# Will this change to a Trainium2 kernel pass its check?

The kernel runs 3 model parts in a row (switch, bloom560, glmedge) on the 8 cores of one Trainium2 chip. It is written with Tile and Bass and kept as a source tree under src/, which a build step joins into one file. The check builds it, runs it in the instruction-level simulator with the race detector on, and compares the outputs with a reference. The source before the change passes.

## The change

~~~diff
--- a/src/common/columns.py
+++ b/src/common/columns.py
@@ -20,11 +20,12 @@
 def put(k, out, at, rows, x, m=128):
     return k.nc.tensor.matmul(out[0:m, at : at + rows], x, k.a.ident[0:rows, 0:rows], start=True, stop=True)
 def turn_sixes(k, out):
-    a, v = k.a, k.nc.vector
     for i in range(6):
-        last = put(k, out, 4 * i, 4, a.six[0:4, i:768:6])
-    k.pe.wait(v, k.pe(last))
-    return k.dve(v.tensor_copy(a.colv[:, 0:EXT], out[:, 0:EXT]))
+        last = put(k, out, 4 * i, 4, k.a.six[0:4, i:768:6])
+    return k.pe(last)
+def copy_sixes(k, out, tick):
+    k.pe.wait(k.nc.vector, tick)
+    return k.dve(k.nc.vector.tensor_copy(k.a.colv[:, 0:EXT], out[:, 0:EXT]))
 def turn_rest(k, out):
     a = k.a
     for i in range(6):
--- a/src/schedule.py
+++ b/src/schedule.py
@@ -14,9 +14,8 @@
         switch.dispatch(k)
         exchange(k, [(a.sent_in[:], a.sent[:])], rearrange=ROWS, sizes=dict(j=16))
         switch.expert(k)
-        flag = read_flag(k)
         exchange(k, [(a.back_in[:], a.back[:])], rearrange=ROWS, sizes=dict(j=16))
-        fallback(k, flag)
+        fallback(k, read_flag(k))
         bloom.begin(k)
         halves = enumerate((a.zall2_0, a.zall2_1))
         exchange(k, [(out[:].rearrange("p r k t -> p r (k t)"), a.z2t[:, c, :, :].rearrange("p k t -> p (k t)")) for c, out in halves], repeat="R p f -> S p R f")
--- a/src/switch/sections.py
+++ b/src/switch/sections.py
@@ -20,7 +20,7 @@
         nc.scalar.preload_act_table_set(LN_EXP)
         first = constants.begin(k)
         k.pool.wait(nc.tensor, first)
-        warm(k, 3, 8)
+        warm(k, 3, 12)
         got_i = k.load_index()
         got_x = front.load_x(k, 0, 2) | front.load_x(k, 2, 2) | front.load_x(k, 4, 4)
         got_w = qkv.load_w(k)
@@ -34,32 +34,29 @@
             if i % 2:
                 x.rstd(i // 2)
         nc.tensor.wait_ge(*got_s)
-        gain = columns.turn_sixes(k, a.bank(1))
-        warm(k, 3, 3)
+        sixes = columns.turn_sixes(k, a.bank(1))
         for i in range(4):
             x.scale(i)
             if i % 2:
                 x.turn(i // 2)
+        gain = columns.copy_sixes(k, a.bank(1), sixes)
         got_b = load.load_bias(k)
         load.load_out_projection(k)
         load.load_own_tokens(k)
         route.load_gates(k)
         load.load_expert(k, "gate")
         load.load_expert(k, "up")
-        x.square(4)
-        x.square(6)
         for engine in (nc.scalar, nc.vector):
             k.dve.wait(engine, gain)
-        landed(nc.tensor, *got_r)
-        rest_turned = columns.turn_rest(k, a.bank(1))
-        x.out(0, 1)
-        x.out(0, 0)
-        x.out(0, 2)
+        for b in (1, 0, 2):
+            x.out(0, b)
         k.pool.wait(nc.tensor, got_w[qkv.K])
         first_k = qkv.project(k, qkv.K, 0, x)
-        x.square(5)
+        k.pool.wait(nc.tensor, got_w[qkv.Q])
+        first_q = qkv.project(k, qkv.Q, 0, x)
+        for i in range(4, 8):
+            x.square(i)
         x.rstd(2)
-        x.square(7)
         x.rstd(3)
         for i in range(4, 8):
             x.scale(i)
@@ -70,16 +67,16 @@
         late = constants.build(k)
         zeros = k.pool(nc.gpsimd.memset(a.mix1[:], 0.0))
         bloom_load.load_qkv(k, prepare.zero(k))
-        k.pool.wait(nc.tensor, got_w[qkv.Q])
-        first_q = qkv.project(k, qkv.Q, 0, x)
         keys = [qkv.keys(k, 0, first_k, on_act=True)]
-        columns.copy_rest(k, a.bank(1), rest_turned)
+        queries = qkv.queries(k, 0, first_q, on_act=True)
         for b in range(3):
             x.out(1, b)
         second_k = qkv.project(k, qkv.K, 1, x)
-        queries = qkv.queries(k, 0, first_q, on_act=True)
+        landed(nc.tensor, *got_r)
+        rest_turned = columns.turn_rest(k, a.bank(7))
         k.pool.wait(nc.vector, first)
         own = qkv.own(k, 0, queries)
+        columns.copy_rest(k, a.bank(7), rest_turned)
         k.pool.wait(nc.tensor, got_w[qkv.V])
         keys[0][0].wait(nc.tensor, keys[0][1])
         first_v = qkv.project_v(k, 0, x, range(4))
~~~

## Review

The change moves the gain copy, the rest turns and the second projection around in src/switch/sections.py, and moves the flag read in src/schedule.py. What follows qkv.own in that section, and which sections follow it?

~~~text
$ cat -n src/switch/sections.py | sed -n '80,159p'
80	        queries = qkv.queries(k, 0, first_q, on_act=True)
81	        k.pool.wait(nc.vector, first)
82	        own = qkv.own(k, 0, queries)
83	        k.pool.wait(nc.tensor, got_w[qkv.V])
84	        keys[0][0].wait(nc.tensor, keys[0][1])
85	        first_v = qkv.project_v(k, 0, x, range(4))
86	        keys.append(qkv.keys(k, 1, second_k, on_act=True))
87	        first_v = qkv.values(k, 0, first_v, ones)
88	        for ticket in got_b:
89	            nc.vector.wait_ge(*ticket)
90	        attention.Attention(k, x, ones, {0: [*keys, (k.dve, own)], 1: [(k.act, first_v)]}, (late, zeros)).run()
91	def dispatch(k):
92	    a = k.a
93	    with section(
94	        k, "switch_dispatch",
95	        pe="ps ident selg compact xo got1 wo1 sel h1 zeros below mown owner mine ones split blocks nrowb",
96	        act="ps zeros junk_s rr h1",
97	        dve="ps gown mown rank sel pos16 selg gall mall sums mine owner split nrow nrowb cnt row16 val compact count comb expand h1 rr",
98	    ):
99	        rest(k, "mix1")
100	        bloom_load.load_up(k, (0, 1))
101	        route.masks(k)
102	        route.sender(k)
103	        outproj.begin(k)
104	        touch(k, pe="wo1", act="sent", dve="h1", bank=6, spare=5)
105	        warm(k, 6, 2)
106	        outproj.select(k, outproj.project(k))
107	        finished(k, k.act, "sent")
108	        finished(k, k.dve, "sent")
109	        resume(k)
110	        warm(k, 6, 10)
111	        route.gated(k)
112	        route.turn(k, route.receiver(k))
113	def expert(k):
114	    nc, a = k.nc, k.a
115	    with section(
116	        k, "switch_experts",
117	        pe="ps sent_in compact hc w_e_gate w_e_up hid1 w_e_down expand eo zeros",
118	        act="ps zeros colv hc relu1 eo back wraw2 wqkv2",
119	        dve="ps colv cnt ncmax flag hc relu1 hid1 eo back alibi2 wqkv2 wext2",
120	        pool="hid1 alibi2",
121	    ):
122	        touch(k, pe="compact", act="hc relu1", dve="hid1", spare=5)
123	        warm(k, 6, 2)
124	        tail = k.pool(nc.gpsimd.memset(a.hid1[:, :, experts.SLOTS :], 0.0))
125	        got_down = load.load_expert(k, "down")
126	        bloom_load.load_out_projection(k)
127	        bloom_load.load_up(k, (3, 4, 5))
128	        ready = experts.compaction(k)
129	        aside = chain(prepare.alongside(k), route.overflow(k))
130	        hid = experts.gate_up(k, ready, aside)
131	        for _ in aside:
132	            pass
133	        experts.expand(k, hid, experts.down(k, hid, tail, got_down))
~~~

The diff splits turn_sixes in src/common/columns.py into a turn and a copy, and the new order uses bank 7 for the rest. What do turn_rest and copy_rest read, write and wait for, and which columns of a bank do they take?

~~~text
$ cat -n src/common/columns.py | sed -n '1,60p'
1	from src.common.arena import BF
2	from src.common.stream import bunch
3	SIXES, EIGHTS = ("bloom560_g_a", "bloom560_b_a", "switch_g_m", "switch_g_a"), ("bloom560_g_m", "bloom560_b_m", "glmedge_g_m", "glmedge_g_m")
4	EXT, EIGHT, SLOPE = 24, 36, 68
5	QUADS, ROWS = "bloom560_b_up", ("bloom560_b_q", "bloom560_b_k", "bloom560_b_v")
6	AT = {QUADS: 0} | {name: 32 + i for i, name in enumerate(ROWS)}
7	NT = 32 + len(ROWS)
8	def load_sixes(k):
9	    vec = {name: k.ins[name][:] for name in SIXES}
10	    return bunch(k, [(k.a.six, k.a.six[i : i + 1, 0 : vec[name].shape[0]], vec[name].unsqueeze(0)) for i, name in enumerate(SIXES)])
11	def load_rest(k):
12	    a, st, ins = k.a, k.stream, k.ins
13	    got = [st.load(a.eight, a.eight[i : i + 1, :], ins[name][:].unsqueeze(0)) for i, name in enumerate(EIGHTS[:2])]
14	    got.append(st.load(a.eight, a.eight[2:4, :], ins["glmedge_g_m"][:].rearrange("(h f) -> h f", h=2)))
15	    got.append(st.load(a.sloperow, a.sloperow[0:1, :], ins["bloom560_slope"][:].unsqueeze(0)))
16	    for i, name in enumerate(ROWS):
17	        st.load(a.vrows, a.vrows[i : i + 1, :], ins[name][:].unsqueeze(0))
18	    st.load(a.vquads, a.vquads[0:8, :], ins[QUADS][:].rearrange("(c f) -> c f", c=8))
19	    return got
20	def put(k, out, at, rows, x, m=128):
21	    return k.nc.tensor.matmul(out[0:m, at : at + rows], x, k.a.ident[0:rows, 0:rows], start=True, stop=True)
22	def turn_sixes(k, out):
23	    a, v = k.a, k.nc.vector
24	    for i in range(6):
25	        last = put(k, out, 4 * i, 4, a.six[0:4, i:768:6])
26	    k.pe.wait(v, k.pe(last))
27	    return k.dve(v.tensor_copy(a.colv[:, 0:EXT], out[:, 0:EXT]))
28	def turn_rest(k, out):
29	    a = k.a
30	    for i in range(6):
31	        put(k, out, EXT + 2 * i, 2, a.six[0:2, 768 + i : 768 + i + 6 * 42 + 1 : 6], 43)
32	    for i in range(8):
33	        put(k, out, EIGHT + 4 * i, 4, a.eight[0:4, i::8])
34	    return k.pe(k.nc.tensor.matmul(out[:, SLOPE : SLOPE + 2], a.ones[0:1, :], a.sloperow[0:1, :], start=True, stop=True))
35	def copy_rest(k, out, tick):
36	    a, v = k.a, k.nc.vector
37	    k.pe.wait(v, tick)
38	    v.tensor_copy(a.colv[0:43, EXT:EIGHT], out[0:43, EXT:EIGHT])
39	    v.tensor_copy(a.bx2[0:43, :], out[0:43, EXT + 1 : EIGHT : 2])
40	    v.tensor_copy(a.ba2[:], a.colv[:, 1:EXT:4])
41	    return k.dve(v.tensor_copy(a.colv[:, EIGHT:], out[:, EIGHT : SLOPE + 2]))
42	def six(a, name, i):
43	    at = 4 * i + SIXES.index(name)
44	    return a.colv[:, at : at + 1]
45	def ext(a, name, i):
46	    at = EXT + 2 * i + SIXES.index(name)
47	    return a.colv[0:43, at : at + 1]
48	def eight(a, name, i, half=0):
49	    at = EIGHT + 4 * i + EIGHTS.index(name) + half
50	    return a.colv[:, at : at + 1]
51	def slope(a, head):
52	    return a.colv[:, SLOPE + head : SLOPE + head + 1]
53	def turn(k, out):
54	    a, t, n, out = k.a, k.nc.tensor, len(ROWS), out.bitcast(BF)
55	    for i in range(4):
56	        t.transpose(out[:, 8 * i : 8 * i + 8], a.vquads[0:8, i::4], a.ident[0:8, 0:8])
57	    return t.transpose(out[:, 32:NT], a.vrows[0:n, :], a.ident[0:n, 0:n])
58	def turned(a, name, i=0):
59	    return a.cols[:, AT[name] + i : AT[name] + i + 1]
~~~

The new order runs both projections before the squares of tiles 4 to 7. Which banks do project, keys, queries, own and project_v in src/switch/qkv.py use, and which waits do they set?

~~~text
$ cat -n src/switch/qkv.py | sed -n '1,80p'
1	import concourse.bass as bass
2	from src.common.kernel import ACTF
3	from src.switch.config import KT
4	Q, K, V = range(3)
5	def natural(half):
6	    return half.rearrange("p (i t q) -> p t q i", i=4, q=32)
7	def tiles(half, back=False):
8	    x = half.rearrange("p (t u) -> p t u", t=4)
9	    return (x[:, :, ::-1] if back else x).rearrange("p t (q i) -> p t q i", i=4)
10	def load_w(k):
11	    a, ins = k.a, k.ins
12	    return {m: k.stream.load(a.w_raw, a.w_raw[:, m, :, :], ins[f"switch_w_{'qkv'[m]}"][:, :].rearrange("(p k) c -> p k c", p=128)) for m in (K, Q, V)}
13	def own_first(k, got, half):
14	    g, w, ticks = k.nc.gpsimd, k.a.w_raw, {}
15	    for m in (K, Q, V):
16	        g.wait_ge(*got[m])
17	        ticks[m] = k.pool(g.tensor_copy(w[:, m, :, 0:64], w[:, m, :, bass.ds(half * 128, 64)]))
18	    return ticks
19	def heads(k, m, t):
20	    return k.a.w_raw[:, m, t, 0:128]
21	def project(k, m, n, tokens):
22	    nc, a = k.nc, k.a
23	    for t in range(KT):
24	        tokens.wait(nc.tensor, "out", n, t)
25	        last = nc.tensor.matmul(a.bank({Q: 6, K: 2}[m] + n), heads(k, m, t), a.h1t[:, t, 512 * n : 512 * n + 512], start=t == 0, stop=t == KT - 1)
26	    return k.pe(last)
27	def keys(k, n, projected, on_act):
28	    nc, out, in_ = k.nc, tiles(k.a.k1[:, 512 * n : 512 * n + 512]), natural(k.a.bank(2 + n))
29	    eng, c, copy = (nc.scalar, k.act, nc.scalar.copy) if on_act else (nc.vector, k.dve, nc.vector.tensor_copy)
30	    k.pe.wait(eng, projected)
31	    return c, c(copy(out, in_))
32	def queries(k, n, projected, on_act):
33	    nc, out, in_ = k.nc, tiles(k.a.qf1[:, 512 * n : 512 * n + 512], back=True), natural(k.a.bank(6 + n))
34	    eng, c = (nc.scalar, k.act) if on_act else (nc.vector, k.dve)
35	    k.pe.wait(eng, projected)
36	    return c, c(eng.activation(out, in_, ACTF.Copy, scale=0.125) if on_act else eng.tensor_scalar_mul(out, in_, 0.125))
37	def own(k, n, ready):
38	    cols = slice(512 * n, 512 * n + 512)
39	    ready[0].wait(k.nc.vector, ready[1])
40	    return k.dve(k.nc.vector.tensor_scalar_mul(k.a.qa1[:, cols], k.a.qf1[:, cols], k.a.side[:, 0:1]))
41	def shared(k):
42	    return k.dve(k.nc.vector.tensor_scalar_mul(k.a.qb1[:], k.a.qf1[:, bass.ds(k.half * 512, 512)], k.a.side[:, 1:2]))
43	VALUES = (2, 5)
44	def project_v(k, n, tokens, parts):
45	    nc, a = k.nc, k.a
46	    for i in parts:
47	        at = 512 * n + 128 * i
48	        for t in range(KT):
49	            tokens.wait(nc.tensor, "out", n, t)
50	            last = nc.tensor.matmul(a.bank(VALUES[n])[:, 128 * i : 128 * i + 128], a.h1t[:, t, at : at + 128], heads(k, V, t), start=t == 0, stop=t == KT - 1)
51	    return k.pe(last)
52	def values(k, n, projected, ones):
53	    a, s = k.a, k.nc.scalar
54	    k.pe.wait(s, projected)
55	    k.pool.wait(s, ones)
56	    return k.act(s.copy(a.v1[:, 4 * n : 4 * n + 4, :, 0:64], a.bank(VALUES[n]).rearrange("p (i h c) -> p i h c", i=4, h=2)))
~~~

Line 25 of src/switch/qkv.py puts Q with n = 1 in bank 6 + 1 = 7, the bank that turn_rest would now use, and copy_rest now follows qkv.own on the vector engine. What in src/switch/attention.py next writes bank 7, and does its wait cover copy_rest?

~~~text
$ cat -n src/switch/attention.py | sed -n '1,80p'
1	import concourse.bass as bass
2	from src.common.softmax import Units, spread
3	from src.switch import qkv
4	class Attention(Units):
5	    units = [(0, i, 1024) for i in range(8)] + [(1, i, 1024) for i in range(4)]
6	    on_dve = (1, 3, 5, 7, 9)
7	    def __init__(self, k, tokens, ones, ready, late):
8	        super().__init__(k)
9	        self.late = late
10	        a = k.a
11	        self.key, self.v = a.k1, a.v1
12	        self.s, self.p, self.pt, self.nat, self.negm, self.rec, self.back = a.s1, a.p1, a.pt1, a.nat1, a.negm1, a.rec1, a.flip
13	        self.tokens, self.ones, self.ready = tokens, ones, ready
14	    def first_v(self):
15	        qkv.project_v(self.k, 1, self.tokens, range(2))
16	    def second_v(self):
17	        self.v1 = qkv.values(self.k, 1, qkv.project_v(self.k, 1, self.tokens, range(2, 4)), self.ones)
18	    def second_q(self):
19	        k = self.k
20	        tick = qkv.queries(k, 1, qkv.project(k, qkv.Q, 1, self.tokens), on_act=False)
21	        self.ready[4] = [(k.dve, qkv.own(k, 1, tick))]
22	    def shared_q(self):
23	        self.ready[8] = [(self.k.dve, qkv.shared(self.k))]
24	    def score(self, u):
25	        for counter, tick in self.ready.get(u, ()):
26	            counter.wait(self.k.nc.tensor, tick)
27	        super().score(u)
28	    def turn(self, u, *only):
29	        if u == 1:
30	            self.k.act.wait(self.k.nc.tensor, self.v1)
31	        super().turn(u, *only)
32	    def mix(self, u):
33	        if u == 0:
34	            self.k.act.wait(self.k.nc.tensor, self.v1)
35	        super().mix(u)
36	    def send(self, first, n, on_act=False):
37	        for engine, tick in zip((self.k.nc.tensor, self.k.nc.vector, self.k.nc.scalar), (*self.late, self.late[1])):
38	            self.k.pool.wait(engine, tick)
39	        super().send(first, n, on_act)
40	    def q(self, head, tile):
41	        return (self.k.a.qb1 if head else self.k.a.qa1)[:, 128 * tile : 128 * tile + 128]
42	    def bias(self, head, tile, n):
43	        table, at = (self.k.a.bias_b, 128 * (3 - tile)) if head else (self.k.a.bias_a, 128 * (7 - tile))
44	        return table[:, at : at + n]
45	    def weights(self, p, j):
46	        return p[:, 512 * (j // 4) + j % 4 : 512 * (j // 4) + 512 : 4]
47	    def sent(self, g, i, n, turned, on_act):
48	        k = self.k
49	        if g < 2:
50	            return spread(k.a.mix1[0:64, :, 64 * g : 64 * g + 64], i, n, turned)
51	        half = k.half_s if on_act else k.half
52	        return spread(Shifted(k.a.mix1[64:128, :, :], half * 64), i, n, turned)
53	    def run(self):
54	        super().run({
55	            (1, "score"): self.first_v, (2, "score"): self.second_v, (3, "score"): self.second_q, (6, "mix"): self.shared_q,
56	        })
57	class Shifted:
58	    def __init__(self, tile, at):
59	        self.tile, self.at = tile, at
60	    def __getitem__(self, key):
61	        rows, receivers, columns = key
62	        return self.tile[rows, receivers, bass.ds(self.at + columns.start, columns.stop - columns.start)]
63	    def rearrange(self, pattern, **sizes):
64	        return self.tile[:, :, bass.ds(self.at, 64)].rearrange(pattern, **sizes)
~~~

The hazards are a bank 7 overwrite before copy_rest, readers of colv, bx2 or ba2 that relied on own or an earlier tick, and the later flag read. Which lines in src touch ba2, bx2, colv or the columns helpers?

~~~text
$ grep -rnE '\bba2\b|\bbx2\b|colv|columns\.|\bext\(|\beight\(|\bslope\(|\bsix\(' src
src/bloom560/sections.py:25:        pe="ps ident vrows vquads wraw2 ba2 wext2 bx2 wqkv2 zall2_0 zall2_1 vt2 qa2 qb2 k2 p2 pt2 v2 nat2 zeros",
src/bloom560/sections.py:47:        dve="w3u colv",
src/bloom560/plan.py:20:        ("colv", [70], F32), ("ba2", [6], BF), ("bx2", [6], BF), ("negm2", [16], F32), ("rec2", [8], F32), ("bias2", [4], F32), ("st2", [4, 6], F32), ("mv2", [2], F32), ("shift2", [1], F32), end=A0 + 48_160,
src/bloom560/outproj.py:47:            out, g, b = a.h3t[:, t, :], eight(a, "bloom560_g_m", t), eight(a, "bloom560_b_m", t)
src/bloom560/prepare.py:18:    dve.wait(v, dve(v.tensor_scalar_mul(a.alibi2[:, 0, :], ints, columns.slope(a, 0))))
src/bloom560/prepare.py:20:    scaled = dve(v.tensor_scalar_mul(a.alibi2[:, 1, :], ints, columns.slope(a, 1)))
src/bloom560/prepare.py:32:            dve(v.scalar_tensor_tensor(out, a.wext2[0:43, :, t - 1, :], columns.ext(a, "bloom560_g_a", t - 1), out, op0=ALU.mult, op1=ALU.add))
src/bloom560/prepare.py:34:            scaled = act(s.activation(a.wqkv2[:, t, :, :], a.wraw2[:, :, t, :], ACTF.Copy, scale=columns.six(a, "bloom560_g_a", t)))
src/bloom560/prepare.py:38:    pe.wait(v, pe(columns.turn(k, a.bank(7))))
src/bloom560/prepare.py:39:    cols = dve(v.tensor_copy(a.cols[:], a.bank(7).bitcast(BF)[:, 0 : columns.NT]))
src/bloom560/prepare.py:45:            nc.tensor.matmul(out, a.wraw2[:, m, t, :], a.ba2[:, t : t + 1], start=t == 0, stop=False)
src/bloom560/prepare.py:47:            last = nc.tensor.matmul(out, a.wext2[0:43, m, t, :], a.bx2[0:43, t : t + 1], start=False, stop=t == KIN - 1)
src/bloom560/prepare.py:50:    at = columns.AT["bloom560_b_q"]
src/switch/experts.py:16:            scale = six(a, "switch_g_m", t)
src/switch/fallback.py:13:        nc.vector.tensor_scalar_mul(a.ft[:, t, :], turned[:, 128 * t : 128 * t + 128], six(a, "switch_g_m", t))
src/switch/sections.py:15:        act="ps x1all junk_s r1 colv h1t qf1 k1 v1 s1 negm1 p1 pt1 mix1",
src/switch/sections.py:16:        dve="ps counti row16 colv ba2 bx2 x1all junk_v r1 h1t side k1 qf1 qa1 qb1 bias_a bias_b s1 negm1 pt1 rec1 nat1 mix1",
src/switch/sections.py:19:        got_s = columns.load_sixes(k)
src/switch/sections.py:27:        got_r = columns.load_rest(k)
src/switch/sections.py:37:        gain = columns.turn_sixes(k, a.bank(1))
src/switch/sections.py:54:        rest_turned = columns.turn_rest(k, a.bank(1))
src/switch/sections.py:76:        columns.copy_rest(k, a.bank(1), rest_turned)
src/switch/sections.py:118:        act="ps zeros colv hc relu1 eo back wraw2 wqkv2",
src/switch/sections.py:119:        dve="ps colv cnt ncmax flag hc relu1 hid1 eo back alibi2 wqkv2 wext2",
src/switch/front.py:54:            out, in_, g = a.h1t[:, c, 512 * n : 512 * n + 512], a.bank(TURNED[b], dtype=BF)[:, 512 * (c % 2) :][:, 0:512], six(a, "switch_g_a", c)
src/switch/attention.py:62:        return self.tile[rows, receivers, bass.ds(self.at + columns.start, columns.stop - columns.start)]
src/common/columns.py:27:    return k.dve(v.tensor_copy(a.colv[:, 0:EXT], out[:, 0:EXT]))
src/common/columns.py:38:    v.tensor_copy(a.colv[0:43, EXT:EIGHT], out[0:43, EXT:EIGHT])
src/common/columns.py:39:    v.tensor_copy(a.bx2[0:43, :], out[0:43, EXT + 1 : EIGHT : 2])
src/common/columns.py:40:    v.tensor_copy(a.ba2[:], a.colv[:, 1:EXT:4])
src/common/columns.py:41:    return k.dve(v.tensor_copy(a.colv[:, EIGHT:], out[:, EIGHT : SLOPE + 2]))
src/common/columns.py:42:def six(a, name, i):
src/common/columns.py:44:    return a.colv[:, at : at + 1]
src/common/columns.py:45:def ext(a, name, i):
src/common/columns.py:47:    return a.colv[0:43, at : at + 1]
src/common/columns.py:48:def eight(a, name, i, half=0):
src/common/columns.py:50:    return a.colv[:, at : at + 1]
src/common/columns.py:51:def slope(a, head):
src/common/columns.py:52:    return a.colv[:, SLOPE + head : SLOPE + head + 1]
src/glmedge/mlp.py:15:        self.ticks[name] = [k.act(s.activation(w[:, 0, t, :], w[:, 0, t, :], ACTF.Copy, scale=eight(k.a, "glmedge_g_m", t))) for t in range(KT)]
(41 lines in all)
~~~

The diff moves read_flag to after the exchange of back in src/schedule.py. Which lines in src define read_flag, fallback and the flag tile, and who writes and loads it?

~~~text
$ grep -rnE flag src
src/switch/fallback.py:38:def read_flag(k):
src/switch/fallback.py:39:    return k.nc.values_load(k.a.flag[0:1, 0:1], min_val=0, max_val=1)
src/switch/fallback.py:40:def fallback(k, flag):
src/switch/fallback.py:41:    with k.tc.If(flag != 0, preferred_fallthrough_block=False):
src/switch/sections.py:119:        dve="ps colv cnt ncmax flag hc relu1 hid1 eo back alibi2 wqkv2 wext2",
src/switch/route.py:64:    dve(v.tensor_copy(a.flag[0:1, 0:1], one(10)))
src/switch/plan.py:44:    ("rank", [8], F32), ("val", [2, 2], F32), ("nrow", [2], F32), ("nrowb", [2], BF), ("cnt", [64], F32), ("selg", [2, 128], BF), ("ncmax", [12], F32), ("flag", [2], I32), end=WU2 + 65_536,
src/schedule.py:5:from src.switch.fallback import fallback, read_flag
src/schedule.py:17:        flag = read_flag(k)
src/schedule.py:19:        fallback(k, flag)
~~~

The diff shows one context of src/schedule.py. What does its whole sequence do around the flag read, the exchange and the fallback?

~~~text
$ cat -n src/schedule.py | sed -n '1,60p'
1	from src.bloom560 import sections as bloom
2	from src.common.exchange import Blocks, Rows, exchange, on_rank0
3	from src.glmedge import sections as glm
4	from src.switch import sections as switch
5	from src.switch.fallback import fallback, read_flag
6	HEADS, ROWS = "R p S t -> S p R t", "R (S j) a f -> S (R j) a f"
7	def run(k):
8	    a = k.a
9	    y0, y1 = Rows(k, a.y0b, k.outs[0]), Rows(k, a.y1b, k.outs[1])
10	    y2 = Blocks(k, [(a.y2_0, a.y2all_0, slice(0, 1024)), (a.y2_1, a.y2all_1, slice(1024, 2048))], k.outs[2])
11	    with k.tc.manual_schedule():
12	        switch.attend(k)
13	        exchange(k, [(a.got1[:], a.mix1[:])], rearrange=HEADS)
14	        switch.dispatch(k)
15	        exchange(k, [(a.sent_in[:], a.sent[:])], rearrange=ROWS, sizes=dict(j=16))
16	        switch.expert(k)
17	        flag = read_flag(k)
18	        exchange(k, [(a.back_in[:], a.back[:])], rearrange=ROWS, sizes=dict(j=16))
19	        fallback(k, flag)
20	        bloom.begin(k)
21	        halves = enumerate((a.zall2_0, a.zall2_1))
22	        exchange(k, [(out[:].rearrange("p r k t -> p r (k t)"), a.z2t[:, c, :, :].rearrange("p k t -> p (k t)")) for c, out in halves], repeat="R p f -> S p R f")
23	        bloom.attend(k)
24	        y0.own()
25	        exchange(k, [(a.got2[:], a.mix2[:])], rearrange=HEADS)
26	        y0.send()
27	        bloom.feed(k)
28	        exchange(k, [(a.x4n[:], a.z4[1:32:2, :])], repeat="R j f -> S (R j) f")
29	        y1.send()
30	        glm.feed(k)
31	        on_rank0(k, lambda: (y0.store(), y1.own(), y1.store()))
32	        parts = [(a.parts3_0[:], a.part3_0[:]), (a.parts3_1[:], a.part3_1[:])]
33	        exchange(k, parts, lambda: (glm.finish(k), y2.own()), y2.moves(), rearrange="R (S j) f -> S (R j) f", sizes=dict(j=16))
34	        on_rank0(k, y2.store)
~~~

The flag tile is written at src/switch/route.py line 64 and stands in src/switch/plan.py line 44, in a stack with end=WU2 + 65_536. Its placement needs the bloom tiles too, since WU2 may be shared. Which bloom tiles can lie over the bytes of flag while back_in is being exchanged?

~~~text
$ cat -n src/bloom560/plan.py | sed -n '1,70p'
1	from src.common.arena import A0, BF, F32, W0, WD2, WO2, WQ2, WU2, stack
2	PLAN = {
3	    **{f"wd2_{c}": (WD2 + 8192 * c, [4, 1024], BF) for c in range(8)},
4	    **{f"wu2_{c}": (WU2 + 8192 * c, [4096], BF) for c in range(8)},
5	    **stack(WO2, ("wo2", [8, 1024], BF)),
6	    **stack(WQ2, ("wraw2", [3, 6, 128], BF), ("wqkv2", [6, 3, 128], BF), end=A0),
7	    **stack(WU2 + 16_384, ("wext2", [3, 6, 128], BF), end=WU2 + 21_504),
8	    **stack(W0 + 40_960, ("s2", [2, 1024], F32), ("p2", [2, 1024], BF), ("pt2", [2, 1024], BF), end=W0 + 57_344),
9	    **stack(W0 + 57_344, ("alibi2", [2, 1024], F32), end=WU2),
10	    **stack(
11	        A0,
12	        ("y0b", [768], BF), ("z2", [768], BF), ("z2t", [2, 6, 64], BF), ("qa2", [1024], BF), ("qb2", [1024], BF), ("k2", [1024], BF),
13	        ("vt2", [1024], BF), ("v2", [8, 2, 65], BF), ("nat2", [4, 64], BF), end=A0 + 22_016,
14	    ),
15	    **stack(A0 + 22_016, ("zall2_0", [8, 6, 64], BF), ("zall2_1", [8, 6, 64], BF), ("mix2", [8, 128], BF), ("got2", [8, 128], BF)),
16	    **stack(A0 + 22_016, ("hid2", [32, 128], BF), ("h3t", [8, 128], BF), ("z3", [1024], BF)),
17	    **stack(A0 + 38_944, ("y1b", [1024], BF), ("brow2", [2, 1024], BF), end=A0 + 45_088),
18	    **stack(
19	        A0 + 47_136,
20	        ("colv", [70], F32), ("ba2", [6], BF), ("bx2", [6], BF), ("negm2", [16], F32), ("rec2", [8], F32), ("bias2", [4], F32), ("st2", [4, 6], F32), ("mv2", [2], F32), ("shift2", [1], F32), end=A0 + 48_160,
21	    ),
22	}
~~~

flag lies in the wu2_7 span of src/bloom560/plan.py. The exchange now stands between the write of flag and its read. What does exchange in src/common/exchange.py do, and to which tiles?

~~~text
$ cat -n src/common/exchange.py | sed -n '1,80p'
1	from concourse import mybir
2	from concourse.replica_groups import get_cc_xor_peer_info
3	from src.common.arena import BF
4	from src.common.kernel import CORES
5	def exchange(k, parts, then=None, moves=(), **pattern):
6	    n, sent = len(parts), k.nc.gpsimd.remote_dma_broadcast_local_sem_inc * len(parts)
7	    outs = [out for out, _ in parts] + [every for _, every, _ in moves]
8	    with k.tc.collective(replica_groups=CORES, shared_outs=outs, sems=n + 1 + len(moves)) as cc:
9	        for (out, in_), sem in zip(parts, cc.sems):
10	            inc = cc.remote_dma_broadcast_einops(out, in_, remote_sem=sem, local_sem=cc.sems[n], **pattern)
11	            cc.wait_inc(sem, inc, acquire=[out])
12	        cc.wait_inc(cc.sems[n], sent, acquire_for_writing=[in_ for _, in_ in parts], block_collective=True)
13	        if then:
14	            then()
15	            send_to_rank0(k, cc, moves, cc.sems[n + 1 :])
16	def on_rank0(k, work):
17	    for arm in k.tc.SwitchCoreId([mybir.EngineType.SP], n=128):
18	        if arm.logical % 8 == 0:
19	            work()
20	def to_rank0(k, moves):
21	    with k.tc.collective(replica_groups=CORES, shared_outs=[every for _, every, _ in moves], sems=len(moves), stream=moves[0][0].tensor.name) as cc:
22	        send_to_rank0(k, cc, moves, cc.sems, barrier=True)
23	def send_to_rank0(k, cc, moves, sems, barrier=False):
24	    for arm in k.tc.SwitchCoreId([mybir.EngineType.Pool], n=128):
25	        rank = arm.logical % 8
26	        if rank:
27	            peer = get_cc_xor_peer_info(arm.logical, rank, node_id_4=arm.node_id_4)
28	            route = dict(pid=peer.peer_pid, routing_id=peer.peer_routing_id, dma_engine_mask=peer.peer_dma_mask)
29	            for (part, _, place), sem in zip(moves, sems):
30	                cc.remote_dma(place(rank), part, remote_sem=sem, **route)
31	            continue
32	        if barrier:
33	            cc.wait_entry_barrier(synchronizes=[])
34	        masks = [get_cc_xor_peer_info(arm.logical ^ r, r, node_id_4=arm.node_id_4).peer_dma_mask for r in range(1, 8)]
35	        for (_, every, _), sem in zip(moves, sems):
36	            cc.wait_inc(sem, sum(mask.bit_count() for mask in masks), acquire=[every])
37	class Rows:
38	    def __init__(self, k, tile, out):
39	        self.k, self.tile = k, tile
40	        self.every = k.nc.dram_tensor(f"{tile.name}_all", [8, 128, tile.shape[1]], BF)
41	        self.rows = out[:, :].rearrange("(b r j) f -> b r j f", b=4, r=8)
42	    def own(self):
43	        self.k.nc.sync.dma_start(out=self.rows[:, 0, :, :], in_=self.tile[:])
44	    def send(self):
45	        to_rank0(self.k, [(self.tile[:], self.every[:, :, :], lambda rank: self.every[rank, :, :])])
46	    def store(self):
47	        pieces = lambda rows: rows.rearrange("r j f -> r (j f)").rearrange("r (c e) -> c r e", e=2048)
48	        for b in range(4):
49	            self.k.nc.sync.dma_start(out=pieces(self.rows[b, 1:, :, :]), in_=pieces(self.every[1:, 32 * b : 32 * b + 32, :]))
50	class Blocks:
51	    def __init__(self, k, tiles, out):
52	        self.k, self.tiles, self.out = k, tiles, out
53	    def own(self):
54	        for tile, _, cols in self.tiles:
55	            self.k.nc.scalar.dma_start(out=self.out[0:16, cols], in_=tile[0:16, :])
56	    def moves(self):
57	        place = lambda every: lambda rank: every[16 * rank : 16 * rank + 16, :]
58	        return [(tile[0:16, :], every[:, :], place(every)) for tile, every, _ in self.tiles]
59	    def store(self):
60	        for _, every, cols in self.tiles:
61	            self.k.nc.sync.dma_start(out=self.out[16:, cols], in_=every[16:, :])
~~~

The attention lines show second_q writing bank 7 from a score hook: Attention.run passes hooks (3, "score") for second_q to Units. Which waits does src/common/softmax.py set for scores, and which banks does it use?

~~~text
$ cat -n src/common/softmax.py | sed -n '1,80p'
1	from src.common.arena import BF
2	from src.common.kernel import ACTF, ALU
3	from src.common.warm import warm
4	COLUMNS = (slice(0, 65), slice(65, 130))
5	def spread(half, i, n, turned):
6	    if n == 4:
7	        return [(half.rearrange("p s (b j) -> p b s j", b=2), turned.rearrange("p (b s j) -> p b s j", b=2, s=8))]
8	    pairs, at = [], 0
9	    while n:
10	        m, b, s = 2 - i % 2 if n > 1 else 1, i // 2, 4 * (i % 2)
11	        pairs.append((half[:, s : s + 4 * m, 32 * b : 32 * b + 32], turned[:, at : at + 128 * m].rearrange("p (s j) -> p s j", j=32)))
12	        i, n, at = i + m, n - m, at + 128 * m
13	    return pairs
14	class Units:
15	    key = v = s = p = pt = nat = negm = rec = back = None
16	    units = on_dve = ()
17	    def __init__(self, k):
18	        self.k, self.t, self.last = k, {}, len(self.units) - 1
19	    def wait(self, engine, *key):
20	        counter, tick = self.t[key]
21	        counter.wait(engine, tick)
22	    def place(self, u):
23	        return self.units[u][1] % 4
24	    def mixed(self, u):
25	        return (6 + u // 4 % 2 if u < self.last else 7 - u // 4 % 2), self.place(u)
26	    def halves(self, u):
27	        n = self.units[u][2] // 128
28	        mid = (n + 1) // 2 if u == self.last else n
29	        return [(i, lo, hi, bank) for i, lo, hi, bank in ((0, 0, mid, 4 + u % 2), (1, mid, n, 0)) if lo < hi]
30	    def score(self, u):
31	        k, nc, (head, tile, n) = self.k, self.k.nc, self.units[u]
32	        if u >= 2:
33	            self.wait(nc.tensor, "max", u - 2)
34	        out = k.a.bank(2 * (u % 2), 2)
35	        for x in range(0, n, 512):
36	            last = nc.tensor.matmul(out[:, x : min(n, x + 512)], self.q(head, tile), self.key[:, x : min(n, x + 512)], start=True, stop=True)
37	        self.t["score", u] = k.pe, k.pe(last)
38	    def maximum(self, u):
39	        k, v, (head, tile, n) = self.k, self.k.nc.vector, self.units[u]
40	        self.wait(v, "score", u)
41	        if u >= 2:
42	            self.wait(v, "exp", u - 2, 0)
43	        self.t["max", u] = k.dve, k.dve(v.tensor_tensor_reduce(
44	            out=self.s[:, u % 2, 0:n], in0=k.a.bank(2 * (u % 2), 2)[:, 0:n], in1=self.bias(head, tile, n), scale=-1.0, scalar=3.0e38,
45	            op0=ALU.add, op1=ALU.min, accum_out=self.negm[:, u : u + 1],
46	        ))
47	    def exp(self, u):
48	        k, s = self.k, self.k.nc.scalar
49	        self.wait(s, "max", u)
50	        if u >= 2:
51	            self.wait(s, "turn", u - 2, 0)
52	        for i, lo, hi, _ in self.halves(u):
53	            x = slice(128 * lo, 128 * hi)
54	            self.t["exp", u, i] = k.act, k.act(s.activation(self.p[:, u % 2, x], self.s[:, u % 2, x], ACTF.Exp, bias=self.negm[:, u : u + 1], scale=-1.0))
55	    def turn(self, u, only=slice(None)):
56	        k, nc = self.k, self.k.nc
57	        for i, lo, hi, bank in self.halves(u)[only]:
58	            self.wait(nc.tensor, "exp", u, i)
59	            if u >= 2:
60	                self.wait(nc.tensor, *(("max", u - 1) if i else ("copy", u - 2, 0)))
61	            for j in range(lo, hi):
62	                last = nc.tensor.transpose(k.a.bank(bank, dtype=BF)[:, 128 * (j - lo) : 128 * (j - lo) + 128], self.weights(self.p[:, u % 2, :], j), k.a.ident[:])
63	            self.t["turn", u, i] = k.pe, k.pe(last)
64	    def copy(self, u):
65	        k, nc = self.k, self.k.nc
66	        on_dve = u in self.on_dve or u == self.last
67	        eng, c, copy = (nc.vector, k.dve, nc.vector.tensor_copy) if on_dve else (nc.scalar, k.act, nc.scalar.copy)
68	        for i, lo, hi, bank in self.halves(u):
69	            self.wait(eng, "turn", u, i)
70	            if u >= 2 and not i:
71	                self.wait(eng, "mix", u - 2)
72	            self.t["copy", u, i] = c, c(copy(self.pt[:, u % 2, 128 * lo : 128 * hi], k.a.bank(bank, dtype=BF)[:, 0 : 128 * (hi - lo)]))
73	    def mix(self, u):
74	        k, nc, (bank, place), taken = self.k, self.k.nc, self.mixed(u), COLUMNS[self.units[u][0]]
75	        if u % 4 == 0 and u >= 8:
76	            self.wait(nc.tensor, "sent", u - 8)
77	        if u == self.last:
78	            self.wait(nc.tensor, "sent", u - 7)
79	        out, v, n = k.a.bank(bank)[:, 128 * place : 128 * place + 65], self.v[:].rearrange("p j h e -> p j (h e)"), self.units[u][2] // 128
80	        for i, lo, hi, _ in self.halves(u):
~~~

By these lines score(2) waits for max(0) on the vector engine, and lines 24 to 25 and 73 to 79 of src/common/softmax.py put the output of mix in banks 6 and 7. In which order does run issue score, the hooks, mix and turn, so that second_q at (3, "score") falls after which vector wait?

~~~text
$ cat -n src/common/softmax.py | sed -n '80,150p'
80	        for i, lo, hi, _ in self.halves(u):
81	            self.wait(nc.tensor, "copy", u, i)
82	            for j in range(lo, hi):
83	                last = nc.tensor.matmul(out, self.pt[:, u % 2, 128 * j : 128 * j + 128], v[:, j, taken], start=j == 0, stop=j == n - 1)
84	        self.t["mix", u] = k.pe, k.pe(last)
85	    def places(self, first, n):
86	        lo = min(self.mixed(u)[1] for u in range(first, first + n))
87	        return slice(lo, lo + n)
88	    def normalize(self, first, n):
89	        k, v, at = self.k, self.k.nc.vector, self.places(first, n)
90	        out = k.a.bank(self.mixed(first)[0]).rearrange("p (u e) -> p u e", u=4)[:, at, :]
91	        self.wait(v, "mix", first + n - 1)
92	        k.dve.wait(v, k.dve(v.reciprocal(self.rec[:, at], out[:, :, 64])))
93	        self.t["nat", first] = k.dve, k.dve(v.tensor_tensor(self.nat[:, at, :], out[:, :, 0:64], self.rec[:, at].unsqueeze(2).broadcast_to([128, n, 64]), op=ALU.mult))
94	    def send(self, first, n, on_act=False):
95	        k, nc, at, head = self.k, self.k.nc, self.places(first, n), self.units[first][0]
96	        self.wait(nc.tensor, "nat", first)
97	        turned = k.a.bank(self.mixed(first)[0], dtype=BF)[0:64, 0:512]
98	        for u in range(at.start, at.stop):
99	            last = nc.tensor.transpose(turned[:, 128 * u : 128 * u + 128], self.nat[:, u, :], self.back[:])
100	        eng, c = (nc.scalar, k.act) if on_act else (nc.vector, k.dve)
101	        k.pe.wait(eng, k.pe(last))
102	        for out, in_ in self.sent(first // 4, at.start, n, turned[:, 128 * at.start : 128 * at.stop], on_act):
103	            last = self.deliver(eng, head, out, in_, on_act)
104	        self.t["sent", first] = c, c(last)
105	    def deliver(self, eng, head, out, in_, on_act):
106	        return eng.copy(out, in_) if on_act else eng.tensor_copy(out, in_)
107	    def run(self, beside):
108	        n = self.last + 1
109	        for step in range(n):
110	            at = lambda place: beside[step, place]() if (step, place) in beside else None
111	            self.score(step)
112	            self.maximum(step)
113	            if step >= 1:
114	                self.exp(step - 1)
115	            at("score")
116	            if step >= 2:
117	                self.turn(step - 2)
118	                self.copy(step - 2)
119	            at("turn")
120	            if step >= 3:
121	                self.mix(step - 3)
122	            at("mix")
123	            if step % 4 == 3 and step >= 7:
124	                self.normalize(step - 7, 4)
125	            if step % 4 == 0 and step >= 8:
126	                self.send(step - 8, 4)
127	        self.exp(n - 1)
128	        self.turn(n - 2)
129	        self.copy(n - 2)
130	        self.turn(n - 1, slice(0, 1))
131	        self.mix(n - 3)
132	        self.turn(n - 1, slice(1, 2))
133	        self.copy(n - 1)
134	        warm(self.k, 1, 1)
135	        self.send(n - 8, 4, on_act=True)
136	        self.mix(n - 2)
137	        self.normalize(n - 4, 3)
138	        self.mix(n - 1)
139	        self.send(n - 4, 3, on_act=True)
140	        self.normalize(n - 1, 1)
141	        self.send(n - 1, 1)
142	        warm(self.k, 1, 5)
~~~

The hook order answers the bank 7 question: score(3) waits max(1) before second_q runs, after copy_rest. The wu2_7 span over flag stays open: which loads does src/bloom560/sections.py issue in begin, right after the fallback?

~~~text
$ cat -n src/bloom560/sections.py | sed -n '1,62p'
1	from src.bloom560 import attention, front, load, mlp, outproj, prepare
2	from src.common.kernel import ACTF
3	from src.common.norm import LN_EXP
4	from src.common.order import finished, section
5	from src.common.stream import rest
6	from src.common.warm import touch, warm
7	from src.glmedge import front as glm_front
8	from src.glmedge import load as glm_load
9	from src.glmedge import mlp as glm_mlp
10	from src.switch import combine
11	def begin(k):
12	    with section(
13	        k, "bloom_norm",
14	        pe="ps comb back_in ident z2 zeros",
15	        act="ps zeros y0b mv2 z2t",
16	        dve="ps y0b st2 mv2 z2",
17	    ):
18	        touch(k, pe="comb", act="z2t", dve="y0b z2")
19	        k.act.wait(k.nc.scalar, k.act(k.nc.scalar.activation(k.a.y0b[:, 767:768], k.a.zeros[:, 0:1], ACTF.Copy)))
20	        front.norm(k, *combine.combine(k))
21	        finished(k, k.dve, "z2t")
22	def attend(k):
23	    with section(
24	        k, "bloom_attention",
25	        pe="ps ident vrows vquads wraw2 ba2 wext2 bx2 wqkv2 zall2_0 zall2_1 vt2 qa2 qb2 k2 p2 pt2 v2 nat2 zeros",
26	        act="ps zeros bias2 qa2 vt2 v2 s2 negm2 p2 pt2 mix2",
27	        dve="ps cols bias2 qa2 qb2 k2 v2 alibi2 negm2 s2 pt2 rec2 nat2 mix2",
28	        pool="strip3",
29	    ):
30	        glm_front.constants(k)
31	        touch(k, pe="wqkv2", act="qa2 vt2 v2 p2", dve="k2 qb2 s2 mix2")
32	        biases = prepare.biases(k)
33	        warm(k, 3, 14)
34	        rest(k, "z2t")
35	        load.load_up(k, (6,))
36	        k.dve.wait(k.nc.sync, biases)
37	        load.load_up(k, (2, 7))
38	        load.load_row_biases(k)
39	        load.load_down(k, range(4))
40	        attention.attention(k, biases)
41	def feed(k):
42	    nc = k.nc
43	    with section(
44	        k, "bloom_mlp",
45	        pe="ps zeros ones brow2 ident y0b got2 wo2 z3 h3t hid2 y1b " + " ".join(f"wd2_{i}" for i in range(8)),
46	        act="ps zeros mv2 shift2 z3 h3t hid2 cols r3 gate3",
47	        dve="w3u colv",
48	    ):
49	        touch(k, pe="wo2 wu2_0 wu2_3 wu2_6 wu2_2 wu2_7 wd2_0 wd2_1", act="hid2", dve="z3 h3t")
50	        rest(k, "mix2")
51	        late = load.load_down(k, range(4, 8))
52	        outproj.begin(k)
53	        warm(k, 2, 4)
54	        ticks = outproj.project(k)
55	        k.pe.wait(nc.sync, ticks[-1])
56	        loaded = glm_load.load_gate_up(k)
57	        ready = outproj.norm(k, ticks)
58	        glm_front.own_rows(k)
59	        finished(k, k.dve, "own3")
60	        gelu = mlp.up(k, ready)
61	        finished(k, k.pe, *(f"wu2_{i}" for i in range(8)))
62	        k.pe.wait(nc.sync, k.pe.n)
~~~

src/bloom560/sections.py loads wu2_7 in bloom.attend (line 37), after begin and after the fallback. In the exchange flag is neither source nor destination. Tile's placement of values_load after the exchange was not read in the Rust part, so that point is likely rather than proved. Does the changed kernel pass?

## Verdict

1. The change delays the gain copy, projects Q early, puts the rest turns in bank 7, copies them after own, and reads flag after the exchange.
2. Bank 7: Q with n = 1 writes it (qkv.py 25). Before, the rest lay in bank 1, copied before own, on which score(0) waits. Now score(2) waits max(0) and score(3) waits max(1) (softmax.py 33), vector ticks after copy_rest, and second_q follows score(3) (softmax.py 111 to 115). Closed.
3. Bank 1: copy_sixes precedes own on the vector engine; score(0) waits for own. Readers of colv in this section wait for gain; copy_rest writes columns from 24 on, while six reads below 24. Closed.
4. Bank 6: own waits for queries, score(0) for own, so mix(0) comes later. Closed.
5. Flag weighs most: wu2_7 covers it but is loaded in bloom.attend, after the fallback. The exchange names only back and back_in. Tile's wait for the register load is likely kept; its Rust part was not read.

Forecast: passes.

## The check

~~~text
tile_stack_switch_bloom560_glmedge.py: 40 modules, 1778 lines
Relative error of output 0 in the simulator: 4.142e-03
Relative error of output 1 in the simulator: 6.884e-03
Relative error of output 2 in the simulator: 8.045e-03
1 passed
~~~

## What the pass rests on

The check passed on the changed kernel. Bank 7 now rests on second_q standing after score(2), which waits for max(0). Where in lib/concourse are the race detector's classes named?

~~~text
$ grep -rnE 'RaceCondition|happens.before|vector clock|race_detect' lib/concourse
(library or docs, not printed)
~~~

The place of second_q is set in src/switch/attention.py, and src/switch/sections.py now holds the changed order. Does the changed text put copy_rest after own and before Attention.run with no tensor-engine wait on its tick?

~~~text
$ cat -n src/switch/sections.py | sed -n '62,90p'
62	            x.scale(i)
63	            if i % 2:
64	                x.turn(i // 2)
65	        k.dve.wait(nc.gpsimd, k.dve.n)
66	        ones = k.pool(nc.gpsimd.memset(a.v1[:, :, :, 64:65], 1.0))
67	        late = constants.build(k)
68	        zeros = k.pool(nc.gpsimd.memset(a.mix1[:], 0.0))
69	        bloom_load.load_qkv(k, prepare.zero(k))
70	        keys = [qkv.keys(k, 0, first_k, on_act=True)]
71	        queries = qkv.queries(k, 0, first_q, on_act=True)
72	        for b in range(3):
73	            x.out(1, b)
74	        second_k = qkv.project(k, qkv.K, 1, x)
75	        landed(nc.tensor, *got_r)
76	        rest_turned = columns.turn_rest(k, a.bank(7))
77	        k.pool.wait(nc.vector, first)
78	        own = qkv.own(k, 0, queries)
79	        columns.copy_rest(k, a.bank(7), rest_turned)
80	        k.pool.wait(nc.tensor, got_w[qkv.V])
81	        keys[0][0].wait(nc.tensor, keys[0][1])
82	        first_v = qkv.project_v(k, 0, x, range(4))
83	        keys.append(qkv.keys(k, 1, second_k, on_act=True))
84	        first_v = qkv.values(k, 0, first_v, ones)
85	        for ticket in got_b:
86	            nc.vector.wait_ge(*ticket)
87	        attention.Attention(k, x, ones, {0: [*keys, (k.dve, own)], 1: [(k.act, first_v)]}, (late, zeros)).run()
88	def dispatch(k):
89	    a = k.a
90	    with section(
~~~

Lines 75 to 87 show copy_rest after own and before Attention.run, with no tensor-engine wait on its tick. The grep showed race classes in lib/concourse/race_detector.pyi, lines 41 to 54, but not the ordering rule. What does that file name, and what is PsumBankConflict?

~~~text
$ cat -n lib/concourse/race_detector.pyi | sed -n '1,75p'
(library or docs, not printed)
~~~

The stub race_detector.pyi names clocks and describes PsumBankConflict as unordered uses of a PSUM bank by two engines in the same quadrant of 32 partitions, or writes to it by matmuls of different row tiles; its Rust code was not read. Moving second_q to the hook of step 0 leaves score(0)'s waits for keys and own, and own precedes copy_rest. Does the check report an unordered use of bank 7?

The change rests on second_q running late: project for Q with n = 1 overwrites bank 7, and the tensor engine has by then waited for max(0) and max(1), which follow copy_rest on the vector engine. At the hook of step 0 the tensor engine has waited for own at most, which now stands ahead of copy_rest. The matmuls of project then write bank 7 while copy_rest may still read it, with nothing ordering the two engines, so the race detector should stop the run.

~~~diff
--- a/src/switch/attention.py
+++ b/src/switch/attention.py
@@ -52,7 +52,7 @@
         return spread(Shifted(k.a.mix1[64:128, :, :], half * 64), i, n, turned)
     def run(self):
         super().run({
-            (1, "score"): self.first_v, (2, "score"): self.second_v, (3, "score"): self.second_q, (6, "mix"): self.shared_q,
+            (1, "score"): self.first_v, (2, "score"): self.second_v, (0, "score"): self.second_q, (6, "mix"): self.shared_q,
         })
 class Shifted:
     def __init__(self, tile, at):
~~~

Data race: the race detector should report a RaceCondition, likely as PsumBankConflict, between the tensor engine's Q matmul of project into bank 7 and a vector copy of copy_rest reading that bank.

~~~text
tile_stack_switch_bloom560_glmedge.py: 40 modules, 1778 lines
E   concourse.bass_interp.WorkerRaceCondition: Worker process crashed during simulation: 1 (exit code 1), 2 (exit code 1), 3 (exit code 1), 4 (exit code 1), 5 (exit code 1), 6 (exit code 1), 7 (exit code 1), 8 (exit code 1)
E   Worker 1 raised bass_rust.PsumBankConflict: PSUM bank conflict (core 0): PE WRITE(ps) and the earlier DVE READ(ps) both use PSUM bank 7, partitions 0-31, and nothing orders them: the earlier instruction is DVE instruction #33 and engine PE is only synchronized with DVE instructions through #29. Two engines may not access one 2048-byte PSUM bank within the same 32-partition quadrant at the same time, reads included and whether or not their bytes overlap (here partitions 0-127 on DVE and 0-127 on PE): the bank is one single-ported RAM per partition and the hardware does not arbitrate. On trn2 the NEFF runs to completion and NRT reports TRAINIUM_NC_ERROR_TYPE_PSUM_COLLISION (NRT_EXEC_COMPLETED_WITH_ERR, code 1004), a colliding read can return corrupted data and a colliding Activation or DVE write is mostly dropped; measured for every pairing of a PE write, an Activation read or write and a DVE read or write in one block, clean across quadrants and across banks. Order the two with a semaphore wait, or put them on different banks. (neuron-cc's scheduler fences such pairs, in a pass co
E   Prior Instruction I-631 : DVE TensorCopy out=[dt.float32@timed_kernel/colv_219_set+36:[[70, 128], [1, 34]]] in=[dt.float32@ps_set+3620:[[4096, 128], [1, 34]]]  update:S[dve]++1 layer=timed_kernel
E   Current Instruction I-670 :  PE Matmult out=[dt.float32@ps_set+3584:[[4096, 128], [1, 512]]] in=[dt.bfloat16@timed_kernel/h1t_118_set+512:[[6144, 128], [1, 512]], dt.bfloat16@timed_kernel/w_raw_110_set:[[3456, 128], [1, 128]]] start_tensor_calc=True stop_tensor_calc=False tile_size=(128, 128) tile_position=(0, 0)  layer=timed_kernel
E   Prior READ AP: PhysicalAccessPattern(ap=[[4096, 128], [1, 34]], offset=3620, dtype=dt.float32, dynamic_ap_info=None, memref='ps', memsetref='ps_set', shape_register=None, bass_ap=None)
E   Current WRITE AP: PhysicalAccessPattern(ap=[[4096, 128], [1, 512]], offset=3584, dtype=dt.float32, dynamic_ap_info=None, memref='ps', memsetref='ps_set', shape_register=None, bass_ap=None)
E   Prior Instruction Traceback:
E     File "test_sim_stack_switch_bloom560_glmedge.py", line 1161, in test_tile_stack_switch_bloom560_glmedge
E       _rtest()
E     File "test_sim_stack_switch_bloom560_glmedge.py", line 867, in test_tile_stack_switch_bloom560_glmedge
E       _ret = tile_stack_switch_bloom560_glmedge_kernel(tc, ins, outs)
E     File "src/main.py:29, in tile_stack_switch_bloom560_glmedge_kernel
E       schedule__run(k)
E     File "src/schedule.py:12, in schedule__run
E       switch_sections__attend(k)
E     File "src/switch/sections.py:79, in switch_sections__attend
E       common_columns__copy_rest(k, a.bank(7), rest_turned)
E     File "src/common/columns.py:42, in common_columns__copy_rest
E       return k.dve(v.tensor_copy(a.colv[:, common_columns__EIGHT:], out[:, common_columns__EIGHT : common_columns__SLOPE + 2]))
E   Current Instruction Traceback:
E     File "test_sim_stack_switch_bloom560_glmedge.py", line 1161, in test_tile_stack_switch_bloom560_glmedge
E       _rtest()
E     File "test_sim_stack_switch_bloom560_glmedge.py", line 867, in test_tile_stack_switch_bloom560_glmedge
E       _ret = tile_stack_switch_bloom560_glmedge_kernel(tc, ins, outs)
E     File "src/main.py:29, in tile_stack_switch_bloom560_glmedge_kernel
E       schedule__run(k)
E     File "src/schedule.py:12, in schedule__run
E       switch_sections__attend(k)
E     File "src/switch/sections.py:87, in switch_sections__attend
E       switch_attention__Attention(k, x, ones, {0: [*keys, (k.dve, own)], 1: [(k.act, first_v)]}, (late, zeros)).run()
E     File "src/switch/attention.py:54, in run
E       super().run({
E     File "src/common/softmax.py:115, in run
E       at("score")
E     File "src/common/softmax.py:110, in <lambda>
E       at = lambda place: beside[step, place]() if (step, place) in beside else None
E     File "src/switch/attention.py:20, in second_q
E       tick = switch_qkv__queries(k, 1, switch_qkv__project(k, switch_qkv__Q, 1, self.tokens), on_act=False)
E     File "src/switch/qkv.py:25, in switch_qkv__project
E       last = nc.tensor.matmul(a.bank({switch_qkv__Q: 6, switch_qkv__K: 2}[m] + n), switch_qkv__heads(k, m, t), a.h1t[:, t, 512 * n : 512 * n + 512], start=t == 0, stop=t == switch_config__KT - 1)
E   (The other workers' errors are in this exception's `raised`, and on stderr.)
1 failed
~~~

## Why

In the changed src/switch/sections.py, turn_rest writes into PSUM bank 7 and copy_rest reads it on the vector engine after own. The next writer, second_q in src/switch/attention.py, is issued at step 3, after score(2) and score(3) have made PE wait on the vector engine's counter for max(0) and max(1), both later than copy_rest. That kernel passed. With second_q moved to step 0, the run raised PsumBankConflict: PE was synchronized with DVE through #29, while the last copy was #33. That move put second_q ahead of both waits, so it does not show which one suffices; nor do the runs isolate bank 1, bank 6 or the later flag read. Here the bank that turn_rest wrote was overwritten without a report after PE waited on a vector tick later than copy_rest, whereas the failing write had only an earlier one.

Read before the verdict: src/switch/sections.py:80-159, src/common/columns.py:1-60, src/switch/qkv.py:1-80, src/switch/attention.py:1-80, src/schedule.py:1-60, src/bloom560/plan.py:1-70, src/common/exchange.py:1-80, src/common/softmax.py:1-80, src/common/softmax.py:80-150, src/bloom560/sections.py:1-62.
